# Will this change to a Trainium2 kernel pass its check?

The kernel runs 3 model parts in a row (bertl, olmo1, exaone) on the 8 cores of one Trainium2 chip. It is written with Tile and Bass and kept as a source tree under src/, which a build step joins into one file. The check builds it, runs it in the instruction-level simulator with the race detector on, and compares the outputs with a reference. The source before the change passes.

## The change

~~~diff
--- a/src/bertl/chain.py
+++ b/src/bertl/chain.py
@@ -1,4 +1,5 @@
 from src.bertl import attn, inp, mlp, norm, out, qkv
+from src.bertl.config import FT, KT
 from src.common.order import Step
 def chain(s):
     def step(name, run, cost, wait=0.0, **kw):
@@ -12,16 +13,16 @@
         step("sc1", lambda k, s: attn.scores(k, s, 1), 0.6, 0.7),
         step("own", inp.flip_own, 0.3),
         step("mix0", lambda k, s: attn.mix(k, s, 0), 1.6, 0.6),
-        step("mix1", lambda k, s: attn.mix(k, s, 1), 1.6, 3.5),
+        step("mix1", lambda k, s: attn.mix(k, s, 1), 1.6, 6.0),
         step("o", norm.project, 3.0, 0.8),
         step("ln1m", norm.ln1_mean, 0.4, 1.6),
         step("ln1v", norm.ln1_var, 0.4, 8.0),
-        step("up", mlp.up, 6.4, 0.6),
-        step("down", mlp.down, 6.4, 7.0),
+        *(step(f"up{m}", lambda k, s, m=m: mlp.up(k, s, m), 1.6, 0.6 if m == FT - 1 else 0.0, bulk=True) for m in range(FT)),
+        *(step(f"down{m}", lambda k, s, m=m: mlp.down(k, s, m), 0.8, 8.0 if m == KT - 1 else 0.0, bulk=True) for m in range(KT)),
         step("fold", norm.fold, 2.0, 1.4),
         step("ln2m", norm.ln2_mean, 0.4, 1.6),
         step("ln2v", norm.ln2_var, 0.4, 2.4),
     ]
 def tail(s):
-    return [Step(f"b.out.{s}", lambda k: out.out(k, s), 0.7, 0.0, needs=(f"b.ln2v.{s}",))]
+    return [Step(f"b.out.{s}", lambda k: out.out(k, s), 0.7, 0.0, needs=(f"b.ln2v.{s}", "o.u1.B"))]
 
--- a/src/bertl/inp.py
+++ b/src/bertl/inp.py
@@ -14,10 +14,10 @@
         out.append((t[c * OWN + HEAD : (c + 1) * OWN], tail[c]))
     return out
 def own(k):
-    x, pid = k.ins["bertl_x"], k.nc.scalar.partition_id()
-    k.nc.scalar.dma_start(out=k.sb["b.xo.B"][:], in_=x[bass.ds(pid * OWN + T, OWN), :])
-    k.nc.scalar.dma_start(out=k.sb["b.xo.A"][:HEAD, :], in_=x[bass.ds(pid * HEAD, HEAD), :])
-    k.nc.scalar.dma_start(out=k.sb["b.xo.A"][HEAD:, :], in_=x[bass.ds(pid * TAIL + CORES * HEAD, TAIL), :])
+    x, pid = k.ins["bertl_x"], k.nc.sync.partition_id()
+    k.nc.sync.dma_start(out=k.sb["b.xo.B"][:], in_=x[bass.ds(pid * OWN + T, OWN), :])
+    k.nc.sync.dma_start(out=k.sb["b.xo.A"][:HEAD, :], in_=x[bass.ds(pid * HEAD, HEAD), :])
+    k.nc.sync.dma_start(out=k.sb["b.xo.A"][HEAD:, :], in_=x[bass.ds(pid * TAIL + CORES * HEAD, TAIL), :])
 def flip(k, s):
     t, xT = k.sb[f"b.xtok.{s}"], k.sb[f"b.xT.{s}"]
     for kt in range(KT):
--- a/src/bertl/mlp.py
+++ b/src/bertl/mlp.py
@@ -2,18 +2,15 @@
 from src.common import exchange
 from src.common.types import ACT, P
 from src.common.vectors import column
-def up(k, s):
-    w, hid = k.sb["b.wup"], k.sb[f"b.hid.{s}"]
+def up(k, s, m):
+    w, hid, ps = k.sb["b.wup"], k.sb[f"b.hid.{s}"], k.bank("mlp", (CORES, OWN))
     hT = k.sb[f"b.hT.{s}"][:].rearrange("p c (k t) -> p c k t", k=KT)
-    for m in range(FT):
-        ps = k.bank("mlp", (CORES, OWN))
-        k.chain(ps[:], [(w[:, kt, m * P : (m + 1) * P], hT[:, :, kt, :]) for kt in range(KT)])
-        k.act(out=hid[:, m, :], in_=ps[:].rearrange("p c t -> p (c t)"), func=ACT.Gelu_apprx_tanh, bias=column(k, "bertl_b_up")[:, m : m + 1])
-def down(k, s):
-    w, hid = k.sb["b.wdn"], k.sb[f"b.hid.{s}"]
-    for m in range(KT):
-        ps = k.bank("mlp", (T,))
-        k.chain(ps[:], [(w[:, kt, m * P : (m + 1) * P], hid[:, kt, :]) for kt in range(FT)])
-        exchange.to_owners(k, k.sb[f"b.sendd.{s}"][:], ps[:], m, KT)
-    exchange.scatter(k, k.sb[f"b.recvd.{s}"][:], k.sb[f"b.sendd.{s}"][:], stream=s)
+    k.chain(ps[:], [(w[:, kt, m * P : (m + 1) * P], hT[:, :, kt, :]) for kt in range(KT)])
+    k.act(out=hid[:, m, :], in_=ps[:].rearrange("p c t -> p (c t)"), func=ACT.Gelu_apprx_tanh, bias=column(k, "bertl_b_up")[:, m : m + 1])
+def down(k, s, m):
+    w, hid, ps = k.sb["b.wdn"], k.sb[f"b.hid.{s}"], k.bank("mlp", (T,))
+    k.chain(ps[:], [(w[:, kt, m * P : (m + 1) * P], hid[:, kt, :]) for kt in range(FT)])
+    exchange.to_owners(k, k.sb[f"b.sendd.{s}"][:], ps[:], m, KT)
+    if m == KT - 1:
+        exchange.scatter(k, k.sb[f"b.recvd.{s}"][:], k.sb[f"b.sendd.{s}"][:], stream=s)
 
--- a/src/bertl/out.py
+++ b/src/bertl/out.py
@@ -11,8 +11,8 @@
     exchange.gather(k, buf[:, :, :], tok[:], "R p f -> S R p f", stream="out")
     dst = k.outs[0]
     if s == "B":
-        nc.scalar.dma_start(out=dst[T:, :], in_=buf[:, :, :].rearrange("c t d -> (c t) d"))
+        nc.sync.dma_start(out=dst[T:, :], in_=buf[:, :, :].rearrange("c t d -> (c t) d"))
     else:
-        nc.scalar.dma_start(out=dst[: CORES * HEAD, :].rearrange("(c t) d -> c t d", c=CORES), in_=buf[:, :HEAD, :])
-        nc.scalar.dma_start(out=dst[CORES * HEAD : T, :].rearrange("(c t) d -> c t d", c=CORES), in_=buf[:, HEAD:, :])
+        nc.sync.dma_start(out=dst[: CORES * HEAD, :].rearrange("(c t) d -> c t d", c=CORES), in_=buf[:, :HEAD, :])
+        nc.sync.dma_start(out=dst[CORES * HEAD : T, :].rearrange("(c t) d -> c t d", c=CORES), in_=buf[:, HEAD:, :])
 
--- a/src/bertl/plan.py
+++ b/src/bertl/plan.py
@@ -5,8 +5,8 @@
     out = [
         Buf("b.wqkv", (3, KT, P), BF, "start", both("b.v")),
         Buf("b.wo", (KT, KT * P), BF, "start", both("b.o")),
-        Buf("b.wup", (KT, FT * P), BF, "start", both("b.up")),
-        Buf("b.wdn", (FT, KT * P), BF, "start", both("b.down")),
+        Buf("b.wup", (KT, FT * P), BF, "start", both(f"b.up{FT - 1}")),
+        Buf("b.wdn", (FT, KT * P), BF, "start", both(f"b.down{KT - 1}")),
     ]
     for s in "AB":
         def add(name, free, dtype, first, last, rows=P):
@@ -26,16 +26,16 @@
         add("st", (6, 4), F32, "sc0", "sc1")
         add("mix", (T,), BF, "mix0", "o")
         add("recvm", (CORES, OWN), BF, "mix1", "o")
-        add("sendd", (CORES, KT * OWN), BF, "down", "fold")
-        add("recvd", (CORES, KT * OWN), BF, "down", "fold")
+        add("sendd", (CORES, KT * OWN), BF, "down0", "fold")
+        add("recvd", (CORES, KT * OWN), BF, f"down{KT - 1}", "fold")
         add("h", (KT, OWN), F32, "ln1v", "ln2m")
         add("c", (KT, OWN), F32, "ln1m", "ln2v")
         add("sq", (KT, OWN), BF, "ln1m", "ln2v")
         add("sums", (3, OWN), F32, "o", "ln2v")
-        add("hb", (KT * OWN,), BF, "ln1v", "up")
-        add("hT", (CORES, KT * OWN), BF, "ln1v", "up")
-        add("hid", (FT, T), BF, "up", "down")
-        add("y", (KT, OWN), BF, "ln2v", "o.fold." + s)
+        add("hb", (KT * OWN,), BF, "ln1v", f"up{FT - 1}")
+        add("hT", (CORES, KT * OWN), BF, "ln1v", f"up{FT - 1}")
+        add("hid", (FT, T), BF, "up0", f"down{KT - 1}")
+        out.append(Buf(f"b.y.{s}", (KT, OWN), BF, f"b.ln2v.{s}", (f"o.fold.{s}", f"b.out.{s}")))
         add("ytok", (KT * P,), BF, "out", "out", OWN)
     return out
 
--- a/src/common/exchange.py
+++ b/src/common/exchange.py
@@ -1,12 +1,15 @@
 from src.common.types import CORES, GROUP
+def send(k, dst, src, stream, **pattern):
+    if k.sent is not None:
+        k.tc.hold_ready_signals(GROUP, k.sent, stream=stream)
+    with k.tc.collective(replica_groups=GROUP, shared_outs=[dst], sems=1, stream=stream) as cc:
+        inc = cc.remote_dma_broadcast_einops(dst, src, remote_sem=cc.sems[0], **pattern)
+        k.sent = cc.last_trigger.ins
+        cc.wait_inc(cc.sems[0], inc, acquire=[dst])
 def gather(k, dst, src, pattern="R p f -> S p R f", stream=None):
-    with k.tc.collective(replica_groups=GROUP, shared_outs=[dst], sems=1, stream=stream) as cc:
-        inc = cc.remote_dma_broadcast_einops(dst, src, remote_sem=cc.sems[0], repeat=pattern)
-        cc.wait_inc(cc.sems[0], inc, acquire=[dst])
+    send(k, dst, src, stream, repeat=pattern)
 def scatter(k, dst, src, pattern="R p S f -> S p R f", stream=None):
-    with k.tc.collective(replica_groups=GROUP, shared_outs=[dst], sems=1, stream=stream) as cc:
-        inc = cc.remote_dma_broadcast_einops(dst, src, remote_sem=cc.sems[0], rearrange=pattern)
-        cc.wait_inc(cc.sems[0], inc, acquire=[dst])
+    send(k, dst, src, stream, rearrange=pattern)
 def to_owners(k, send, ps, m, kts):
     view = send.rearrange("p c (m t) -> p c m t", m=kts)
     k.copy(view[:, :, m, :], ps.rearrange("p (c t) -> p c t", c=CORES))
--- a/src/common/kit.py
+++ b/src/common/kit.py
@@ -6,10 +6,9 @@
     def __init__(self, tc, ins, outs, arena, banks):
         self.tc, self.nc, self.ins, self.outs = tc, tc.nc, ins, outs
         self.sb, self.banks, self.turn, self.first = arena, banks, 0, None
-        self.pid_v = self.nc.vector.partition_id()
         self.stream = Stream(self)
         self.held = {}
-        self.table = None
+        self.table = self.sent = None
     def bank(self, use, free, dtype=F32, rows=P):
         return self.banks.get(use, free, dtype, rows)
     def mm(self, out, lhsT, rhs, start, stop):
--- a/src/common/order.py
+++ b/src/common/order.py
@@ -1,5 +1,7 @@
-from dataclasses import dataclass, field
+from dataclasses import dataclass
 from concourse import mybir
+SHORT = 1.3
+SLACK = 0.4
 @dataclass
 class Step:
     name: str
@@ -7,7 +9,7 @@
     cost: float = 0.0
     wait: float = 0.0
     needs: tuple = ()
-    loads: list = field(default_factory=list)
+    bulk: bool = False
     start: float = 0.0
 def weave(chains, fillers=()):
     now, done, out = 0.0, {}, []
@@ -18,10 +20,18 @@
         can = []
         for n, c in enumerate(lists):
             if at[n] < len(c) and all(x in done for x in c[at[n]].needs):
-                ready = max([free[n]] + [done[x] for x in c[at[n]].needs])
-                can.append((max(ready, now), -left[n][at[n]], n))
-        now, _, n = min(can)
-        s = lists[n][at[n]]
+                s = c[at[n]]
+                ready = max([now, free[n]] + [done[x] for x in s.needs])
+                can.append((s.bulk or s.cost > SHORT or n >= len(chains), -left[n][at[n]], ready, n, s))
+        can.sort(key=lambda x: x[:2])
+        due = 1e9
+        for _, _, ready, n, s in can:
+            if ready <= now and (s.bulk or now + s.cost <= due + SLACK):
+                break
+            due = min(due, ready)
+        else:
+            now = min(x[2] for x in can if x[2] > now)
+            continue
         s.start, now = now, now + s.cost
         done[s.name] = free[n] = now + s.wait
         at[n] += 1
--- a/src/common/vectors.py
+++ b/src/common/vectors.py
@@ -9,7 +9,7 @@
     for n in names:
         v = k.ins[n]
         count = v.shape[0] // P
-        nc.scalar.dma_start(out=rows[at : at + count, :], in_=v.rearrange("(k p) -> k p", p=P))
+        nc.gpsimd.dma_start(out=rows[at : at + count, :], in_=v.rearrange("(k p) -> k p", p=P))
         k.vectors[n] = (at, count)
         at += count
     assert at <= P
--- a/src/exaone/load.py
+++ b/src/exaone/load.py
@@ -18,9 +18,9 @@
 def tables(k):
     nc, ins = k.nc, k.ins
     for i, n in enumerate(("g_qn", "g_kn")):
-        nc.scalar.dma_start(out=k.sb["e.gainh"][:, i, :], in_=ins[f"exaone_{n}"][:].partition_broadcast(B))
+        nc.gpsimd.dma_start(out=k.sb["e.gainh"][:, i, :], in_=ins[f"exaone_{n}"][:].partition_broadcast(B))
     for i, n in enumerate(("cos", "sin")):
-        nc.scalar.dma_start(out=k.sb["e.turn"][:, i, :], in_=ins[f"exaone_{n}"][0, :].partition_broadcast(B))
+        nc.gpsimd.dma_start(out=k.sb["e.turn"][:, i, :], in_=ins[f"exaone_{n}"][0, :].partition_broadcast(B))
     gain, h = k.sb["e.gain"], k.sb["e.gainh"]
     nc.gpsimd.tensor_copy(out=gain[:, :G, :], in_=h[:, 0:1, :].broadcast_to([B, G, HD]))
     nc.gpsimd.tensor_copy(out=gain[:, G:, :], in_=h[:, 1:, :])
--- a/src/exaone/out.py
+++ b/src/exaone/out.py
@@ -16,5 +16,5 @@
         for kt in range(8):
             k.flip(tr[:, kt * P : (kt + 1) * P], y2[:, half * 8 + kt, :])
         k.copy(tok[:, half * 8 * P : (half + 1) * 8 * P], tr[:])
-    k.nc.scalar.dma_start(out=k.outs[2][:, :], in_=tok[:])
+    k.nc.sync.dma_start(out=k.outs[2][:, :], in_=tok[:])
 
--- a/src/olmo1/chain.py
+++ b/src/olmo1/chain.py
@@ -23,8 +23,8 @@
     steps += [step(f"sc{h}", at(attn.scores, h), "sc", needs=sees(f"k{h}")) for h in range(HEADS)]
     steps += [step(f"mix{h}", at(attn.mix, h), "mix", needs=sees("v")) for h in range(HEADS)]
     steps += [step("o", oproj.oproj), step("fold", norm.fold), step("lnm", norm.ln_mean), step("lnv", norm.ln_var)]
-    steps += [step(f"{n}{m}", at(run, m), "gu") for m in range(FT) for n, run in (("g", mlp.gate), ("u", mlp.up))]
-    steps += [step(f"down{m}", at(mlp.down, m), "down", wait=(3.5, 12.0)[n] if m == KT - 1 else None) for m in range(KT)]
+    steps += [step(f"{n}{m}", at(run, m), "gu", bulk=True) for m in range(FT) for n, run in (("g", mlp.gate), ("u", mlp.up))]
+    steps += [step(f"down{m}", at(mlp.down, m), "down", wait=(3.5, 12.0)[n] if m == KT - 1 else None, bulk=True) for m in range(KT)]
     return steps + [step("out", out.out)]
 def tail(s):
     return [Step(f"o.tok.{s}", lambda k: out.tokens(k, s), COST["tok"]["AB".index(s)], needs=(f"o.out.{s}",))]
--- a/src/olmo1/load.py
+++ b/src/olmo1/load.py
@@ -16,7 +16,7 @@
     t = k.sb["o.rtok"]
     for i, n in enumerate(("cos", "sin")):
         src = k.ins[f"olmo1_{n}"].rearrange("(i p) e -> p i e", p=P)
-        k.nc.scalar.dma_start(out=t[:, :, i, :64], in_=src)
+        k.nc.gpsimd.dma_start(out=t[:, :, i, :64], in_=src)
 def tables(k):
     nc, t = k.nc, k.sb["o.rtok"]
     nc.vector.tensor_copy(out=t[:, :, :, 64:], in_=t[:, :, :, :64])
--- a/src/olmo1/out.py
+++ b/src/olmo1/out.py
@@ -17,5 +17,5 @@
     buf = nc.dram_tensor(f"y1_{s}", [CORES, own, KT * P], BF)
     exchange.gather(k, buf[:, :, :], tok[:], "R p f -> S R p f", stream="out")
     at = FIRST[s]
-    nc.scalar.dma_start(out=k.outs[1][at : at + TOKENS[s], :], in_=buf[:, :, :].rearrange("c t d -> (c t) d"))
+    nc.sync.dma_start(out=k.outs[1][at : at + TOKENS[s], :], in_=buf[:, :, :].rearrange("c t d -> (c t) d"))
 
--- a/src/schedule.py
+++ b/src/schedule.py
@@ -10,10 +10,10 @@
     "b.k.B": (3,),
     "b.o.B": (0, "o.fetch", "e.tables"),
     "b.o.A": (0, "e.kraw"),
-    "b.up.B": (2, "o.foldq"),
-    "b.up.A": (3, "o.foldk"),
-    "b.down.B": (3, "o.foldv"),
-    "b.down.A": (1,),
+    "b.up0.B": (2, "o.foldq"),
+    "b.up0.A": (3, "o.foldk"),
+    "b.down0.B": (3, "o.foldv"),
+    "b.down0.A": (1,),
     "o.q0.A": (2,),
     "o.q0.B": (2,),
     "o.sc0.B": (0, "e.wqkv"),
~~~

## Review

The diff changes Buf lifetimes in src/bertl/plan.py, splits the steps up and down in src/bertl/chain.py, and lets b.y live until both o.fold and b.out. Which lines of src define Buf, place the buffers, and read first and last step names?

~~~text
$ grep -rnE 'Buf\(|class Buf|arena|\.last|\.first|both\(|weave|pid_v|hold_ready|\.loads' src
src/olmo1/plan.py:1:from src.common.arena import Buf, both
src/olmo1/plan.py:10:            end = both(f"o.u{cut.stop // P - 1}")
src/olmo1/plan.py:12:            end = start["o.fold" + name[2:]] if name in ("w_q", "w_k", "w_v") else both("o.o" if name == "w_o" else f"o.down{cut.stop // P - 1}")
src/olmo1/plan.py:13:        out.append(Buf(buf, (rows[name], cut.stop - cut.start), BF, start[buf], end))
src/olmo1/plan.py:17:        Buf("o.wc", (KIN, 3, 2 * P), BF, start["o.foldq"], both("o.v")),
src/olmo1/plan.py:18:        Buf("o.ft", (2, 2 * P), F32, start["o.foldq"], start["o.foldv"]),
src/olmo1/plan.py:19:        Buf("o.rtok", (4, 2, P), BF, start["o.fetch"], "o.tables"),
src/olmo1/plan.py:20:        Buf("o.cos", (4 * P,), BF, "o.tables", both("o.k1")),
src/olmo1/plan.py:21:        Buf("o.sin", (4 * P,), BF, "o.tables", both("o.k1")),
src/olmo1/plan.py:22:        Buf("o.k", (2, 4 * P), BF, both("o.q0"), both("o.sc1")),
src/olmo1/plan.py:23:        Buf("o.v", (4, 2 * P), BF, both("o.v"), both("o.mix1")),
src/olmo1/plan.py:24:        Buf("o.xT", (CORES, KT * OWN["A"]), BF, "o.out.A", "e.norm"),
src/olmo1/plan.py:29:            out.append(Buf(f"o.{name}.{s}", free, dtype, f"o.{first}.{s}", f"o.{last}.{s}", rows))
src/main.py:4:from src.common.arena import Arena, Banks
src/main.py:15:        pool = stack.enter_context(tc.sbuf_pool(name="arena", bufs=1))
src/main.py:17:        arena = Arena(pool, schedule.bufs(order), [s.name for s in order])
src/main.py:18:        schedule.run(Kit(tc, ins, outs, arena, Banks(psum)), order)
src/bertl/plan.py:2:from src.common.arena import Buf, both
src/bertl/plan.py:6:        Buf("b.wqkv", (3, KT, P), BF, "start", both("b.v")),
src/bertl/plan.py:7:        Buf("b.wo", (KT, KT * P), BF, "start", both("b.o")),
src/bertl/plan.py:8:        Buf("b.wup", (KT, FT * P), BF, "start", both("b.up")),
src/bertl/plan.py:9:        Buf("b.wdn", (FT, KT * P), BF, "start", both("b.down")),
src/bertl/plan.py:14:            out.append(Buf(f"b.{name}.{s}", free, dtype, at(first), at(last), rows))
src/schedule.py:3:from src.common.order import Step, weave
src/schedule.py:29:    b_load.first(k)
src/schedule.py:41:    return [Step("start", begin)] + weave(chains, fillers) + [Step("end", lambda k: None)]
src/schedule.py:61:        e_load.loads(k)[name[2:]]()
src/schedule.py:65:            k.first = None
src/schedule.py:68:            k.stream.gate = k.first
src/common/kit.py:6:    def __init__(self, tc, ins, outs, arena, banks):
src/common/kit.py:8:        self.sb, self.banks, self.turn, self.first = arena, banks, 0, None
src/common/kit.py:9:        self.pid_v = self.nc.vector.partition_id()
src/common/kit.py:17:        self.first = self.first or i.ins
src/common/kit.py:26:        self.first = self.first or i.ins
src/common/arena.py:14:class Buf:
src/common/arena.py:24:def both(step):
src/common/arena.py:29:    span = {b.name: (min(at(b.first)), max(at(b.last))) for b in bufs}
src/common/order.py:12:def weave(chains, fillers=()):
src/common/consts.py:2:from src.common.arena import Buf
src/common/consts.py:7:        Buf("c.ident", (P,), BF, first, last),
(90 lines in all)
~~~

The grep put Buf, both and placement in src/common/arena.py, with spans from positions of first and last steps at line 29. How does that file place tiles, decide which bytes may be shared, and choose PSUM banks for k.bank?

~~~text
$ cat -n src/common/arena.py | sed -n '1,80p'
1	from dataclasses import dataclass
2	from src.common.types import BF, F32, P, SIZE, prod
3	LIMIT = 204 * 1024
4	BANK = 2048
5	BANKS = dict(
6	    sc=(0, 1, 2),
7	    tr=(3, 4),
8	    mm=(5, 6),
9	    st=(7,),
10	    mlp=(0, 1, 5, 6),
11	    ex=(2, 3),
12	)
13	@dataclass
14	class Buf:
15	    name: str
16	    free: tuple
17	    dtype: object
18	    first: object
19	    last: object
20	    rows: int = P
21	    @property
22	    def bytes(self):
23	        return -(-prod(self.free) * SIZE[self.dtype] // 64) * 64
24	def both(step):
25	    return f"{step}.A", f"{step}.B"
26	def place(bufs, steps):
27	    when = {s: i for i, s in enumerate(steps)}
28	    at = lambda x: [when[s] for s in ((x,) if isinstance(x, str) else x)]
29	    span = {b.name: (min(at(b.first)), max(at(b.last))) for b in bufs}
30	    assert len(span) == len(bufs), "a name is used twice"
31	    assert all(lo <= hi for lo, hi in span.values()), [n for n, (lo, hi) in span.items() if lo > hi]
32	    length = lambda b: span[b.name][1] - span[b.name][0]
33	    orders = (
34	        lambda b: (span[b.name][0], -b.bytes),
35	        lambda b: (-b.bytes * length(b), span[b.name][0]),
36	        lambda b: (-b.bytes, span[b.name][0]),
37	        lambda b: (-length(b), span[b.name][0]),
38	    )
39	    return min((fill(sorted(bufs, key=o), span) for o in orders), key=lambda x: x[0] > LIMIT)
40	def fill(bufs, span):
41	    done, out, top = [], {}, 0
42	    for b in bufs:
43	        lo, hi = span[b.name]
44	        at = 0
45	        for start, end in sorted((out[o.name], out[o.name] + o.bytes) for o in done if span[o.name][0] <= hi and lo <= span[o.name][1]):
46	            if at + b.bytes <= start:
47	                break
48	            at = max(at, end)
49	        out[b.name] = at
50	        top = max(top, at + b.bytes)
51	        done.append(b)
52	    return top, out
53	class Arena:
54	    def __init__(self, pool, bufs, steps):
55	        self.pool, self.bufs = pool, {b.name: b for b in bufs}
56	        (top, self.at), self.tiles = place(bufs, steps), {}
57	        assert top <= LIMIT, f"the plan takes {top} bytes"
58	    def __getitem__(self, name):
59	        if name not in self.tiles:
60	            b = self.bufs[name]
61	            self.tiles[name] = self.pool.tile([b.rows, *b.free], b.dtype, name=name.replace(".", "_"), offset=self.at[name])
62	        return self.tiles[name]
63	class Banks:
64	    def __init__(self, pool):
65	        self.pool, self.turn, self.count = pool, dict.fromkeys(BANKS, 0), 0
66	    def get(self, use, free, dtype=F32, rows=P):
67	        assert prod(free) * SIZE[dtype] <= BANK
68	        ring = BANKS[use]
69	        bank = ring[self.turn[use] % len(ring)]
70	        self.turn[use] += 1
71	        self.count += 1
72	        return self.pool.tile([rows, *free], dtype, name=f"{use}{bank}_{self.count}", offset=bank * BANK)
~~~

arena.py lines 41-52 share bytes only between disjoint step spans, while lines 66-72 hand out PSUM banks by rotating a ring with no check on the earlier tile. Since mlp rotates over banks 0, 1, 5 and 6, which steps in src take banks, and which use k.held across steps?

~~~text
$ grep -rnE 'k\.bank\(|held|banks\.get|turn\[' src
src/olmo1/norm.py:19:        ps = k.bank("mm", (KIN, own))
src/olmo1/mlp.py:10:    ps, w, at = k.bank("mlp", (CORES, OWN[s])), k.sb[f"o.w{n}{m // GCHUNK}"], m % GCHUNK * P
src/olmo1/mlp.py:14:    k.held["o.g", s] = half(k, s, "g", m)
src/olmo1/mlp.py:16:    gated.silu(k, k.sb[f"o.hid.{s}"][:, m, :], k.held.pop(("o.g", s)), half(k, s, "u", m), k.sb[f"o.t{m % 2}.{s}"][:])
src/olmo1/mlp.py:19:    ps = k.bank("mlp", (TOKENS[s],))
src/olmo1/attn.py:8:        ps = k.bank("sc", (4 * P,))
src/olmo1/attn.py:16:        tr = k.bank("tr", (4, P), BF)
src/olmo1/attn.py:20:    ps = k.bank("mm", (TOKENS[s],))
src/olmo1/load.py:24:        ps = k.bank("tr", (4, P), BF)
src/olmo1/qkv.py:15:    w, flat, ps = k.sb["o.wc"], k.sb[f"o.flat.{s}"], k.bank("mm", (TOKENS[s],))
src/olmo1/qkv.py:23:        ps = k.bank("mm", (2 * P,))
src/olmo1/out.py:13:        ps = k.bank("tr", (KIN * P,), BF, own)
src/olmo1/oproj.py:7:        ps = k.bank("mlp", (TOKENS[s],))
src/bertl/norm.py:12:    ps = k.held["b.z", s] = k.bank("mm", (KT, OWN))
src/bertl/norm.py:20:    norms.center(k, c, k.held.pop(("b.z", s))[:], sums, sq)
src/bertl/norm.py:30:    h, ps = k.sb[f"b.h.{s}"], k.bank("mm", (KT, OWN))
src/bertl/mlp.py:9:        ps = k.bank("mlp", (CORES, OWN))
src/bertl/mlp.py:15:        ps = k.bank("mlp", (T,))
src/bertl/attn.py:9:        ps = k.bank("sc", (T,))
src/bertl/attn.py:16:        tr = k.bank("tr", (3, P), BF)
src/bertl/attn.py:20:    ps = k.bank("mm", (T,))
src/bertl/inp.py:24:        ps = k.bank("tr", (T,), BF)
src/bertl/inp.py:29:    ps = k.bank("tr", (KT, OWN), BF)
src/bertl/qkv.py:5:    w, xT, ps = k.sb["b.wqkv"], k.sb[f"b.xT.{s}"], k.bank("mm", (T,))
src/bertl/qkv.py:15:    w, xT, ps = k.sb["b.wqkv"], k.sb[f"b.xT.{s}"], k.bank("mm", (3, P))
src/bertl/out.py:6:    ps = k.bank("tr", (KT * P,), BF, OWN)
src/common/kit.py:11:        self.held = {}
src/common/kit.py:14:        return self.banks.get(use, free, dtype, rows)
src/common/arena.py:69:        bank = ring[self.turn[use] % len(ring)]
src/common/arena.py:70:        self.turn[use] += 1
src/common/vectors.py:17:    ps = k.bank("tr", (P,), BF)
src/common/norms.py:16:    ps = k.bank("st", (t,))
src/common/norms.py:22:    ps = k.bank("st", (c.shape[2],))
src/exaone/mlp.py:5:    w, x, ps = k.sb[f"e.w{n}"], k.sb["e.x1b"], k.bank("ex", (FT, B))
src/exaone/mlp.py:13:    hid, w, ps = k.sb["e.hid"], k.sb["e.wd"], k.bank("ex", (KT, B))
src/exaone/attn.py:7:    tr = k.bank("tr", (G + 1, B), BF, HD)
src/exaone/attn.py:19:        ps = k.bank("st" if i == 2 else "ex", (width,), rows=ROWS)
src/exaone/attn.py:33:    tr = k.bank("tr", (ST, ROWS), BF)
src/exaone/attn.py:38:    ps = k.bank("st", (ROWS,), rows=B)
src/exaone/attn.py:42:    v, pT, out = k.sb["e.v"], k.sb["e.pT"], k.bank("ex", (B, G), rows=HD)
(46 lines in all)
~~~

That grep answered it: src/olmo1/mlp.py line 14 holds an mlp bank from gate to up, and src/bertl/norm.py lines 12 to 20 hold b.z on an mm bank. What chains, fillers, delays and needs does src/schedule.py feed to weave, which decides what falls between?

~~~text
$ cat -n src/schedule.py | sed -n '1,80p'
1	from src.bertl import chain as b, inp as b_inp, load as b_load, plan as b_plan
2	from src.common import consts, vectors
3	from src.common.order import Step, weave
4	from src.common.types import ENG
5	from src.exaone import chain as e, load as e_load, plan as e_plan
6	from src.exaone.config import VECTORS as E_VECTORS
7	from src.olmo1 import chain as o, fold as o_fold, load as o_load, plan as o_plan
8	from src.olmo1.config import VECTORS as O_VECTORS
9	EVENTS = {
10	    "b.k.B": (3,),
11	    "b.o.B": (0, "o.fetch", "e.tables"),
12	    "b.o.A": (0, "e.kraw"),
13	    "b.up.B": (2, "o.foldq"),
14	    "b.up.A": (3, "o.foldk"),
15	    "b.down.B": (3, "o.foldv"),
16	    "b.down.A": (1,),
17	    "o.q0.A": (2,),
18	    "o.q0.B": (2,),
19	    "o.sc0.B": (0, "e.wqkv"),
20	    "o.g0.A": (0, "e.wo"),
21	    "o.g2.B": (0, "e.v"),
22	    "o.g4.B": (0, "e.wg"),
23	    "o.g6.B": (0, "e.wu"),
24	    "o.down0.B": (0, "e.wd"),
25	}
26	def begin(k):
27	    names = [f"bertl_{n}" for n in b_load.VECTORS] + [f"olmo1_{n}" for n in O_VECTORS] + [f"exaone_{n}" for n in E_VECTORS]
28	    k.at_olmo1 = 0
29	    b_load.first(k)
30	    consts.build(k)
31	    vectors.load(k, names)
32	    b_inp.own(k)
33	def steps():
34	    flips = e.flips()
35	    flips[0].needs = ("b.o.A", "b.o.B")
36	    tables = o.tables()
37	    tables[0].needs = ("b.o.B",)
38	    fillers = [tables, flips, b.tail("A"), b.tail("B"), o.tail("A"), o.tail("B")]
39	    chains = [b.chain("A") + o.chain("A") + e.chain(), b.chain("B") + o.chain("B")]
40	    chains[1].insert(1, Step("vectors", vectors.flip, 0.2, 0.4))
41	    return [Step("start", begin)] + weave(chains, fillers) + [Step("end", lambda k: None)]
42	def starts(order):
43	    out, left = {}, o_load.chunks()
44	    for s in order:
45	        n, *names = EVENTS.get(s.name, (0,))
46	        out |= dict.fromkeys([c[0] for c in left[:n]] + names, s.name)
47	        left = left[n:]
48	    assert not left
49	    return out
50	def bufs(order):
51	    start = starts(order)
52	    return consts.bufs("start", "end") + vectors.bufs("start", "end") + b_plan.bufs() + o_plan.bufs(start) + e_plan.bufs(start)
53	def event(k, name):
54	    if name.startswith("o.fold"):
55	        o_fold.fold(k, name[-1])
56	    elif name == "o.fetch":
57	        o_load.fetch_tables(k)
58	    elif name == "e.tables":
59	        e_load.tables(k)
60	    else:
61	        e_load.loads(k)[name[2:]]()
62	def run(k, order):
63	    with k.tc.manual_schedule(engines={ENG.PE, ENG.Activation}):
64	        for s in order:
65	            k.first = None
66	            s.run(k)
67	            n, *names = EVENTS.get(s.name, (0,))
68	            k.stream.gate = k.first
69	            o_load.load(k, n)
70	            for x in names:
71	                event(k, x)
~~~

The earlier list shows g, u and down banks in src/olmo1/mlp.py sharing the mlp ring with src/bertl/mlp.py. The diff marks these olmo1 steps bulk. What costs, waits and needs does src/olmo1/chain.py give every step, so that the new order can be worked out by hand?

~~~text
$ cat -n src/olmo1/chain.py | sed -n '1,40p'
1	from src.common.order import Step
2	from src.olmo1 import attn, load, mlp, norm, oproj, out, qkv
3	from src.olmo1.config import FT, HEADS, KT
4	COST = dict(
5	    hnm=(0.4, 0.4), hnv=(0.4, 0.4), q=(1.1, 3.2), v=(1.2, 3.2), sc=(0.2, 0.8), mix=(0.4, 2.0), o=(2.2, 6.4),
6	    fold=(1.2, 3.4), lnm=(0.4, 0.5), lnv=(0.5, 0.9), gu=(1.1, 3.2), down=(0.55, 1.6), out=(1.2, 3.4), tok=(1.2, 1.4),
7	)
8	WAIT = dict(
9	    hnm=(1.4, 1.6), hnv=(5.0, 8.0), q=(0.0, 0.0), k=(1.8, 2.4), v=(0.2, 0.4), sc=(1.8, 2.4), mix=(0.5, 0.8), o=(4.0, 12.0),
10	    fold=(0.8, 1.6), lnm=(1.4, 2.6), lnv=(6.0, 13.0), gu=(0.0, 0.0), down=(0.0, 0.0), out=(6.0, 2.0), tok=(0.0, 0.0),
11	)
12	def chain(s):
13	    n = "AB".index(s)
14	    def step(name, run, key=None, wait=None, **kw):
15	        key = key or name
16	        return Step(f"o.{name}.{s}", lambda k: run(k, s), COST.get(key, COST["q"])[n], WAIT[key][n] if wait is None else wait, **kw)
17	    def at(run, i):
18	        return lambda k, s: run(k, s, i)
19	    steps = [step("hnm", norm.hn_mean), step("hnv", norm.hn_var)]
20	    steps += [step(f"{x}{h}", at(qkv.turned, (x, h)), "k" if x == "k" else "q", needs=("o.tables",)) for h in range(HEADS) for x in "qk"]
21	    steps += [step("v", qkv.v)]
22	    sees = (lambda x: (f"o.{x}.A",)) if s == "B" else (lambda x: ())
23	    steps += [step(f"sc{h}", at(attn.scores, h), "sc", needs=sees(f"k{h}")) for h in range(HEADS)]
24	    steps += [step(f"mix{h}", at(attn.mix, h), "mix", needs=sees("v")) for h in range(HEADS)]
25	    steps += [step("o", oproj.oproj), step("fold", norm.fold), step("lnm", norm.ln_mean), step("lnv", norm.ln_var)]
26	    steps += [step(f"{n}{m}", at(run, m), "gu") for m in range(FT) for n, run in (("g", mlp.gate), ("u", mlp.up))]
27	    steps += [step(f"down{m}", at(mlp.down, m), "down", wait=(3.5, 12.0)[n] if m == KT - 1 else None) for m in range(KT)]
28	    return steps + [step("out", out.out)]
29	def tail(s):
30	    return [Step(f"o.tok.{s}", lambda k: out.tokens(k, s), COST["tok"]["AB".index(s)], needs=(f"o.out.{s}",))]
31	def tables():
32	    return [Step("o.tables", load.tables, 0.6, 1.4)]
~~~

The diff replaces the choice rule of weave in src/common/order.py with bulk, SHORT and SLACK. What do the untouched lines of that file, namely the values left, free and lists, do around the replaced part?

~~~text
$ cat -n src/common/order.py | sed -n '1,40p'
1	from dataclasses import dataclass, field
2	from concourse import mybir
3	@dataclass
4	class Step:
5	    name: str
6	    run: object
7	    cost: float = 0.0
8	    wait: float = 0.0
9	    needs: tuple = ()
10	    loads: list = field(default_factory=list)
11	    start: float = 0.0
12	def weave(chains, fillers=()):
13	    now, done, out = 0.0, {}, []
14	    lists = [*chains, *fillers]
15	    at, free = [0] * len(lists), [0.0] * len(lists)
16	    left = [[sum(0.5 * s.cost + 2 * s.wait for s in c[i:]) if n < len(chains) else -1.0 - n for i in range(len(c))] for n, c in enumerate(lists)]
17	    while any(i < len(c) for i, c in zip(at, lists)):
18	        can = []
19	        for n, c in enumerate(lists):
20	            if at[n] < len(c) and all(x in done for x in c[at[n]].needs):
21	                ready = max([free[n]] + [done[x] for x in c[at[n]].needs])
22	                can.append((max(ready, now), -left[n][at[n]], n))
23	        now, _, n = min(can)
24	        s = lists[n][at[n]]
25	        s.start, now = now, now + s.cost
26	        done[s.name] = free[n] = now + s.wait
27	        at[n] += 1
28	        out.append(s)
29	    return out
30	def after(tc, inst, other, sync=True):
31	    kind = mybir.DependencyClass.Sync if sync else mybir.DependencyClass.NoSync
32	    tc.add_manual_dep(inst, other.name, mybir.DependencyInfo(kind, mybir.DependencyReason.DATA), reason="order")
~~~

The listings so far gave the olmo1 costs, the fillers and the old rule, where ready time ranks first. Open hazards: banks held by o.g and b.z, the SBUF spans, the k.sent hold order, and DMA queue moves. What costs, waits and needs does src/bertl/chain.py give, so that the order can be worked out?

~~~text
$ cat -n src/bertl/chain.py | sed -n '1,30p'
1	from src.bertl import attn, inp, mlp, norm, out, qkv
2	from src.common.order import Step
3	def chain(s):
4	    def step(name, run, cost, wait=0.0, **kw):
5	        return Step(f"b.{name}.{s}", lambda k: run(k, s), cost, wait, **kw)
6	    return [
7	        step("flip", inp.flip, 2.8, 0.6),
8	        step("q", qkv.q, 1.6, 0.6, needs=("vectors",)),
9	        step("k", qkv.key, 1.6, 0.6),
10	        step("sc0", lambda k, s: attn.scores(k, s, 0), 0.6),
11	        step("v", qkv.v, 1.6, 0.3),
12	        step("sc1", lambda k, s: attn.scores(k, s, 1), 0.6, 0.7),
13	        step("own", inp.flip_own, 0.3),
14	        step("mix0", lambda k, s: attn.mix(k, s, 0), 1.6, 0.6),
15	        step("mix1", lambda k, s: attn.mix(k, s, 1), 1.6, 3.5),
16	        step("o", norm.project, 3.0, 0.8),
17	        step("ln1m", norm.ln1_mean, 0.4, 1.6),
18	        step("ln1v", norm.ln1_var, 0.4, 8.0),
19	        step("up", mlp.up, 6.4, 0.6),
20	        step("down", mlp.down, 6.4, 7.0),
21	        step("fold", norm.fold, 2.0, 1.4),
22	        step("ln2m", norm.ln2_mean, 0.4, 1.6),
23	        step("ln2v", norm.ln2_var, 0.4, 2.4),
24	    ]
25	def tail(s):
26	    return [Step(f"b.out.{s}", lambda k: out.out(k, s), 0.7, 0.0, needs=(f"b.ln2v.{s}",))]
~~~

The values FT, KT and HEADS decide how many steps each chain has, and the exaone chain follows olmo1 on chain A in src/schedule.py line 39. What are those constants and the exaone step costs?

~~~text
$ grep -rnE '^ *(FT|KT|HEADS|KIN|OWN|TOKENS|FIRST|GCHUNK|T|HEAD|TAIL|[A-Z, ]+) = |Step\(|step\(|st\(' src
src/olmo1/chain.py:4:COST = dict(
src/olmo1/chain.py:8:WAIT = dict(
src/olmo1/chain.py:14:    def step(name, run, key=None, wait=None, **kw):
src/olmo1/chain.py:16:        return Step(f"o.{name}.{s}", lambda k: run(k, s), COST.get(key, COST["q"])[n], WAIT[key][n] if wait is None else wait, **kw)
src/olmo1/chain.py:19:    steps = [step("hnm", norm.hn_mean), step("hnv", norm.hn_var)]
src/olmo1/chain.py:20:    steps += [step(f"{x}{h}", at(qkv.turned, (x, h)), "k" if x == "k" else "q", needs=("o.tables",)) for h in range(HEADS) for x in "qk"]
src/olmo1/chain.py:21:    steps += [step("v", qkv.v)]
src/olmo1/chain.py:23:    steps += [step(f"sc{h}", at(attn.scores, h), "sc", needs=sees(f"k{h}")) for h in range(HEADS)]
src/olmo1/chain.py:24:    steps += [step(f"mix{h}", at(attn.mix, h), "mix", needs=sees("v")) for h in range(HEADS)]
src/olmo1/chain.py:25:    steps += [step("o", oproj.oproj), step("fold", norm.fold), step("lnm", norm.ln_mean), step("lnv", norm.ln_var)]
src/olmo1/chain.py:26:    steps += [step(f"{n}{m}", at(run, m), "gu") for m in range(FT) for n, run in (("g", mlp.gate), ("u", mlp.up))]
src/olmo1/chain.py:27:    steps += [step(f"down{m}", at(mlp.down, m), "down", wait=(3.5, 12.0)[n] if m == KT - 1 else None) for m in range(KT)]
src/olmo1/chain.py:28:    return steps + [step("out", out.out)]
src/olmo1/chain.py:30:    return [Step(f"o.tok.{s}", lambda k: out.tokens(k, s), COST["tok"]["AB".index(s)], needs=(f"o.out.{s}",))]
src/olmo1/chain.py:32:    return [Step("o.tables", load.tables, 0.6, 1.4)]
src/olmo1/norm.py:4:EPS = "c.eps6"
src/olmo1/config.py:1:KT = 16
src/olmo1/config.py:2:KIN = 8
src/olmo1/config.py:3:HEADS = 2
src/olmo1/config.py:4:FT = 8
src/olmo1/config.py:5:FIRST = dict(A=0, B=128)
src/olmo1/config.py:6:TOKENS = dict(A=128, B=384)
src/olmo1/config.py:7:OWN = dict(A=16, B=48)
src/olmo1/config.py:8:SCALE = 0.088388348
src/olmo1/config.py:9:GCHUNK, DCHUNK = 2, 4
src/olmo1/config.py:10:SHARDS = dict(w_q=(None, 8), w_k=(None, 8), w_v=(None, 8), w_o=(8, None), w_gate=(None, 8), w_up=(None, 8), w_down=(8, None))
src/olmo1/config.py:11:VECTORS = ["g_a", "g_m"]
src/main.py:8:ALL = ("core_a", "core_b", "hbm")
src/main.py:9:LAYERS = dict(bertl=BERTL, olmo1=OLMO1, exaone=EXAONE)
src/bertl/chain.py:4:    def step(name, run, cost, wait=0.0, **kw):
src/bertl/chain.py:5:        return Step(f"b.{name}.{s}", lambda k: run(k, s), cost, wait, **kw)
src/bertl/chain.py:7:        step("flip", inp.flip, 2.8, 0.6),
src/bertl/chain.py:8:        step("q", qkv.q, 1.6, 0.6, needs=("vectors",)),
src/bertl/chain.py:9:        step("k", qkv.key, 1.6, 0.6),
src/bertl/chain.py:10:        step("sc0", lambda k, s: attn.scores(k, s, 0), 0.6),
src/bertl/chain.py:11:        step("v", qkv.v, 1.6, 0.3),
src/bertl/chain.py:12:        step("sc1", lambda k, s: attn.scores(k, s, 1), 0.6, 0.7),
src/bertl/chain.py:13:        step("own", inp.flip_own, 0.3),
src/bertl/chain.py:14:        step("mix0", lambda k, s: attn.mix(k, s, 0), 1.6, 0.6),
src/bertl/chain.py:15:        step("mix1", lambda k, s: attn.mix(k, s, 1), 1.6, 3.5),
(118 lines in all)
~~~

The constants came out (olmo1 FT 8, KT 16, HEADS 2), but 118 matches were cut at 40, so the exaone costs did not show. Chain A ends with them, and weave's ranking counts them. What costs and waits does src/exaone/chain.py list?

~~~text
$ grep -rnE . src/exaone/chain.py
1:from src.common.order import Step
2:from src.exaone import attn, cache, mlp, oproj, out, qkv
3:from src.exaone.config import PAIRS
4:def chain():
5:    last = f"e.flip{PAIRS - 1}"
6:    return [
7:        Step("e.qkv", qkv.qkv, 3.3, 5.0),
8:        Step("e.qT", attn.queries, 0.4, 0.8),
9:        Step("e.sc", attn.scores, 4.5, 3.6, needs=(last,)),
10:        Step("e.pT", attn.flip, 0.7, 0.7),
11:        Step("e.mix", attn.mix, 5.0, 3.2),
12:        Step("e.o", oproj.oproj, 1.1, 3.0),
13:        Step("e.norm", oproj.norm, 0.4, 3.0),
14:        Step("e.gu", mlp.gate_up, 3.6, 1.4),
15:        Step("e.down", mlp.down, 1.8, 6.0),
16:        Step("e.fold", out.fold, 0.9, 0.8),
17:        Step("e.norm2", out.norm, 0.4, 2.6),
18:        Step("e.out", out.out, 1.0),
19:    ]
20:def flips():
21:    return [Step(f"e.flip{j}", lambda k, j=j: cache.flip(k, j), 0.6, 1.0) for j in range(PAIRS)]
~~~

Those lines gave the exaone sum: 23.1 of cost and 30.1 of wait, so 71.75 in weave's ranking. Worked by hand, the new rule likely puts o.sc0.B between o.g0.A and o.u0.A while o.g is held. How many sc banks does src/olmo1/attn.py take in one score step for stream B?

~~~text
$ cat -n src/olmo1/attn.py | sed -n '1,30p'
1	from src.common import softmax
2	from src.common.types import BF, P
3	from src.olmo1.config import FIRST, SCALE, TOKENS
4	def scores(k, s, h):
5	    q, key, st = k.sb[f"o.q.{s}"], k.sb["o.k"], k.sb[f"o.st.{s}"]
6	    for i in range(TOKENS[s] // P):
7	        n = FIRST[s] + (i + 1) * P
8	        ps = k.bank("sc", (4 * P,))
9	        k.mm(ps[:, :n], q[:, h, i * P : (i + 1) * P], key[:, h, :n], True, False)
10	        k.mm(ps[:, n - P : n], k.sb["c.ident"][:], k.sb["c.causal"][:], False, True)
11	        softmax.rows(k, k.sb[f"o.p{h}{i}.{s}"][:, :n], ps[:, :n], st[:, h * 3 + i, :], SCALE)
12	def mix(k, s, h):
13	    v, pT, base, tiles = k.sb["o.v"], k.sb[f"o.pT{h}.{s}"], FIRST[s] // P, TOKENS[s] // P
14	    for i in range(tiles):
15	        keys = base + i + 1
16	        tr = k.bank("tr", (4, P), BF)
17	        for j in range(keys):
18	            k.flip(tr[:, j, :], k.sb[f"o.p{h}{i}.{s}"][:, j * P : (j + 1) * P])
19	        k.copy(pT[:, :keys, i * P : (i + 1) * P], tr[:, :keys, :])
20	    ps = k.bank("mm", (TOKENS[s],))
21	    for j in range(base + tiles):
22	        first = max(0, j - base) * P
23	        k.mm(ps[:, first:], v[:, j, h * P : (h + 1) * P], pT[:, j, first:], j == 0, j == base + tiles - 1)
24	    k.copy(k.sb[f"o.mix.{s}"][:, h, :], ps[:])
~~~

The bank lists at src/common/arena.py lines 6 and 10 share banks 0 and 1 between sc and mlp, and line 72 passes a fixed offset to pool.tile. What do the library's tile pools do when a new tile is asked for at an offset where an older tile is still to be read?

~~~text
$ grep -rnE 'offset.*(overlap|release|alias|tile)|(overlap|release|alias).*offset|def release|released|after release|use.after' lib/concourse
(library or docs, not printed)
~~~

The loop at src/olmo1/attn.py lines 6 to 8 takes three sc banks for B (384 over 128), so banks 0, 1 and 2. The library grep showed tile_rust.pyi lines 75, 101 and 174 naming release, without the rule. What do the docs say of a slot taken while its older tile still has readers?

~~~text
$ grep -rnE '[Dd]eadlock|offset=|overlap.*tile|tile.*overlap|releas.*tile|tile.*releas|slot.*wait|manual_schedule|stale' docs
(library or docs, not printed)
~~~

The docs grep answered it in programming-models/02-tile.md: line 48 makes a first write wait for earlier users of those bytes, and line 206 says that, under a fixed written order, the compile ends in a deadlock if an instruction needs a slot freed only by a later one on the same engine. Does the changed kernel stop there? The k.sent hold, the DMA queue moves and the SBUF total were not read and stay open.

## Verdict

1. The change rewrites weave: a short step of a main chain (cost at most 1.3, not bulk, no filler) now ranks before bulk steps, and olmo1 g and u become bulk. Before, the earliest ready time ranked first.
2. src/olmo1/mlp.py line 14 keeps the gate's PSUM bank in k.held until line 16 reads it. Banks.get (arena.py lines 66-72) rotates without looking at held tiles. Banks 0 and 1 are in both sc and mlp (lines 6 and 10), and 5 and 6 in mm and mlp. Step order was the protection.
3. After g0.A, sc0.B (0.8, short) outranks u0.A.
4. sc0.B takes three sc banks (attn.py lines 6-8): 0, 1 and 2. g0.A likely holds bank 0: 24 bertl mlp takes plus likely 16 in o.A. Later, mix0.B or o.B, with larger remainders, can likely also enter a pair.
5. Tile makes sc0.B's matmul on that bank wait for the silu in u0.A. schedule.py line 63 fixes the PE and Activation orders, with sc0.B's instructions first, so the waits likely form a cycle.
6. b.z: likely safe, as down0.B likely takes bank 0. b.y's span covers both o.fold and b.out. Open: k.sent, the queue moves, and SBUF total. The bank cycle weighs most.

Forecast: deadlock.

## The check

~~~text
tile_stack_bertl_olmo1_exaone.py: 45 modules, 1217 lines
E   concourse.bass_interp.DeadlockException: Deadlock detected!
E   Tile e_wg_2701 (needed by I-3747, InstRemoteWaitInc from src/common/stream.py:10) is waiting for a slot of tag 'offset=0 bytes=16384 bufs=1 align_bytes=32' of pool 'arena' (bufs=1); all of that tag's slots are held by e_kT_1014.
E   Tile sc0_144_1747 (needed by I-1748, InstMatmult from src/common/kit.py:15) is waiting for a slot of tag 'offset=0 bytes=2048 bufs=1 align_bytes=32' of pool 'banks' (bufs=1); all of that tag's slots are held by mlp0_142_1715.
E   If the tiles on a line above must be live at the same time, raise bufs= for their tag or give some of them another tag.
E   If tiles on the same bytes must be live at the same time, give one of them other bytes, for example with offset= or a larger ring window.
Core 0 deadlocked waiting for tile slot e_wg_2701 (space=SB, bytes=2097152, tag=Some("offset=0 bytes=16384 bufs=1 align_bytes=32_arena_95")) in I-3747
Core 0 deadlocked waiting for tile slot sc0_144_1747 (space=PSUM, bytes=262144, tag=Some("offset=0 bytes=2048 bufs=1 align_bytes=32_banks_98")) in I-1748
(cores stuck: [0]; every core's waits and its program are in check.log)
1 failed
~~~

## Finding the cause

The check printed a build deadlock: sc0_144_1747, needed by I-1748, waits for bank 0, held by mlp0_142_1715; the pair predicted for g0.A and sc0.B is likely but not yet named. Which instructions, by source line, does check.log connect with these two tiles?

~~~text
$ grep -rnE 'mlp0_142|sc0_144|mlp1_14|I-174[0-9]|I-171[0-9]|e_kT_1014' check.log
2:Core 0, ins I-1749, InstMatmult from src/common/kit.py:15 deadlocked waiting for instruction I-1748, InstMatmult from src/common/kit.py:15 to start in instruction I-1749
3:Core 0, ins I-1751, InstTensorReduce from src/common/softmax.py:4 deadlocked waiting for instruction I-1749, InstMatmult from src/common/kit.py:15 to complete in instruction I-1751
4:Core 0, ins I-1751, InstTensorReduce from src/common/softmax.py:4 deadlocked waiting for instruction I-1748, InstMatmult from src/common/kit.py:15 to complete in instruction I-1751
7:Core 0, ins I-1753, InstActivation from src/common/kit.py:31 deadlocked waiting for instruction I-1749, InstMatmult from src/common/kit.py:15 to complete in instruction I-1753
12:Core 0, ins I-1757, InstMatmult from src/common/kit.py:15 deadlocked waiting for instruction I-1749, InstMatmult from src/common/kit.py:15 to start in instruction I-1757
110:Core 0, ins I-1841, InstMatmult from src/common/kit.py:15 deadlocked waiting for instruction I-1748, InstMatmult from src/common/kit.py:15 to start in instruction I-1841
112:Core 0, ins I-1842, InstMatmult from src/common/kit.py:15 deadlocked waiting for instruction I-1748, InstMatmult from src/common/kit.py:15 to start in instruction I-1842
116:Core 0, ins I-1844, InstTensorReduce from src/common/softmax.py:4 deadlocked waiting for instruction I-1748, InstMatmult from src/common/kit.py:15 to start in instruction I-1844
122:Core 0, ins I-1846, InstActivation from src/common/kit.py:31 deadlocked waiting for instruction I-1748, InstMatmult from src/common/kit.py:15 to start in instruction I-1846
7385:Core 0, ins I-3615, BassTilePoolBoundary (release boundary of pool banks) from src/main.py:14 deadlocked waiting for instruction I-1749, InstMatmult from src/common/kit.py:15 to complete in instruction I-3615
7950:Core 0, ins I-3615, BassTilePoolBoundary (release boundary of pool banks) from src/main.py:14 deadlocked waiting for instruction I-1748, InstMatmult from src/common/kit.py:15 to complete in instruction I-3615
8927:Core 0, ins I-3616, BassTilePoolBoundary (release boundary of pool arena) from src/main.py:14 deadlocked waiting for instruction I-1749, InstMatmult from src/common/kit.py:15 to complete in instruction I-3616
9522:Core 0, ins I-3616, BassTilePoolBoundary (release boundary of pool arena) from src/main.py:14 deadlocked waiting for instruction I-1748, InstMatmult from src/common/kit.py:15 to complete in instruction I-3616
10509:Core 0, ins I-3768, BassTileRelease from test_sim_stack_bertl_olmo1_exaone.py::865 deadlocked waiting for instruction I-1749, InstMatmult from src/common/kit.py:15 to complete in instruction I-3768
10587:Core 0, ins I-3775, BassTileRelease from test_sim_stack_bertl_olmo1_exaone.py::865 deadlocked waiting for instruction I-1749, InstMatmult from src/common/kit.py:15 to complete in instruction I-3775
[cut]
~~~

The bank is held between line 14 and line 16 of src/olmo1/mlp.py. What does that file show of when the gate tile is read, and how many mlp banks does one half take?

~~~text
$ cat -n src/olmo1/mlp.py | sed -n '1,30p'
1	from src.common import exchange, gated
2	from src.common.types import CORES, P
3	from src.olmo1.config import DCHUNK, FT, GCHUNK, KT, OWN, TOKENS
4	def half(k, s, n, m):
5	    h2 = k.sb[f"o.h2.{s}"][:].rearrange("p c (k t) -> p c k t", k=KT)
6	    if s == "A":
7	        if (n, m) == ("g", 0):
8	            exchange.side_by_side(k, k.sb["o.h2k.A"][:], k.sb["o.h2.A"][:], 4)
9	        h2 = k.sb["o.h2k.A"][:].rearrange("p k (c t) -> p c k t", c=CORES)
10	    ps, w, at = k.bank("mlp", (CORES, OWN[s])), k.sb[f"o.w{n}{m // GCHUNK}"], m % GCHUNK * P
11	    k.chain(ps[:], [(w[:, kt, at : at + P], h2[:, :, kt, :]) for kt in range(KT)])
12	    return ps[:].rearrange("p c t -> p (c t)")
13	def gate(k, s, m):
14	    k.held["o.g", s] = half(k, s, "g", m)
15	def up(k, s, m):
16	    gated.silu(k, k.sb[f"o.hid.{s}"][:, m, :], k.held.pop(("o.g", s)), half(k, s, "u", m), k.sb[f"o.t{m % 2}.{s}"][:])
17	def down(k, s, m):
18	    hid, send = k.sb[f"o.hid.{s}"], k.sb[f"o.sendd.{s}"]
19	    ps = k.bank("mlp", (TOKENS[s],))
20	    w, at = k.sb[f"o.wd{m // DCHUNK}"], m % DCHUNK * P
21	    k.chain(ps[:], [(w[:, kt, at : at + P], hid[:, kt, :]) for kt in range(FT)])
22	    exchange.to_owners(k, send[:], ps[:], m, KT)
23	    if m == KT - 1:
24	        exchange.scatter(k, k.sb[f"o.recvd.{s}"][:], send[:], stream=s)
~~~

A patch can touch the ranking in weave. What are the exact lines of the changed src/common/order.py?

~~~text
$ cat -n src/common/order.py | sed -n '1,50p'
1	from dataclasses import dataclass
2	from concourse import mybir
3	SHORT = 1.3
4	SLACK = 0.4
5	@dataclass
6	class Step:
7	    name: str
8	    run: object
9	    cost: float = 0.0
10	    wait: float = 0.0
11	    needs: tuple = ()
12	    bulk: bool = False
13	    start: float = 0.0
14	def weave(chains, fillers=()):
15	    now, done, out = 0.0, {}, []
16	    lists = [*chains, *fillers]
17	    at, free = [0] * len(lists), [0.0] * len(lists)
18	    left = [[sum(0.5 * s.cost + 2 * s.wait for s in c[i:]) if n < len(chains) else -1.0 - n for i in range(len(c))] for n, c in enumerate(lists)]
19	    while any(i < len(c) for i, c in zip(at, lists)):
20	        can = []
21	        for n, c in enumerate(lists):
22	            if at[n] < len(c) and all(x in done for x in c[at[n]].needs):
23	                s = c[at[n]]
24	                ready = max([now, free[n]] + [done[x] for x in s.needs])
25	                can.append((s.bulk or s.cost > SHORT or n >= len(chains), -left[n][at[n]], ready, n, s))
26	        can.sort(key=lambda x: x[:2])
27	        due = 1e9
28	        for _, _, ready, n, s in can:
29	            if ready <= now and (s.bulk or now + s.cost <= due + SLACK):
30	                break
31	            due = min(due, ready)
32	        else:
33	            now = min(x[2] for x in can if x[2] > now)
34	            continue
35	        s.start, now = now, now + s.cost
36	        done[s.name] = free[n] = now + s.wait
37	        at[n] += 1
38	        out.append(s)
39	    return out
40	def after(tc, inst, other, sync=True):
41	    kind = mybir.DependencyClass.Sync if sync else mybir.DependencyClass.NoSync
42	    tc.add_manual_dep(inst, other.name, mybir.DependencyInfo(kind, mybir.DependencyReason.DATA), reason="order")
~~~

The log shows I-1748 as a PE matmul on o_k and o_q_B, thus a score step of B, with only I-1740 and I-1716 as unsynchronised predecessors. The read confirmed one held mlp bank per gate. Do the gated.py instructions come before or after I-1748?

~~~text
$ grep -rnE '(_142_|_143_|_144_|I-17[34][0-9]:|silu|gated\.py)' check.log
58:Core 0, ins I-1792, InstTensorTensor from src/common/gated.py:4 deadlocked waiting for instruction I-1791, InstActivation from src/common/kit.py:31 to complete in instruction I-1792
59:Core 0, ins I-1792, InstTensorTensor from src/common/gated.py:4 deadlocked waiting for instruction I-1788, InstMatmult from src/common/kit.py:15 to complete in instruction I-1792
60:Core 0, ins I-1792, InstTensorTensor from src/common/gated.py:4 deadlocked waiting for instruction I-1757, InstMatmult from src/common/kit.py:15 to start in instruction I-1792
95:Core 0, ins I-1829, InstTensorTensor from src/common/gated.py:4 deadlocked waiting for instruction I-1826, InstMatmult from src/common/kit.py:15 to complete in instruction I-1829
96:Core 0, ins I-1829, InstTensorTensor from src/common/gated.py:4 deadlocked waiting for instruction I-1828, InstActivation from src/common/kit.py:31 to complete in instruction I-1829
209:Core 0, ins I-1893, InstActivation from src/common/kit.py:31 deadlocked waiting for instruction I-1792, InstTensorTensor from src/common/gated.py:4 to complete in instruction I-1893
212:Core 0, ins I-1894, InstTensorTensor from src/common/gated.py:4 deadlocked waiting for instruction I-1893, InstActivation from src/common/kit.py:31 to complete in instruction I-1894
213:Core 0, ins I-1894, InstTensorTensor from src/common/gated.py:4 deadlocked waiting for instruction I-1891, InstMatmult from src/common/kit.py:15 to complete in instruction I-1894
214:Core 0, ins I-1894, InstTensorTensor from src/common/gated.py:4 deadlocked waiting for instruction I-1850, InstMatmult from src/common/kit.py:15 to start in instruction I-1894
339:Core 0, ins I-1952, InstActivation from src/common/kit.py:31 deadlocked waiting for instruction I-1829, InstTensorTensor from src/common/gated.py:4 to complete in instruction I-1952
342:Core 0, ins I-1953, InstTensorTensor from src/common/gated.py:4 deadlocked waiting for instruction I-1951, InstMatmult from src/common/kit.py:15 to complete in instruction I-1953
343:Core 0, ins I-1953, InstTensorTensor from src/common/gated.py:4 deadlocked waiting for instruction I-1952, InstActivation from src/common/kit.py:31 to complete in instruction I-1953
344:Core 0, ins I-1953, InstTensorTensor from src/common/gated.py:4 deadlocked waiting for instruction I-1811, InstMatmult from src/common/kit.py:15 to start in instruction I-1953
686:Core 0, ins I-2081, InstActivation from src/common/kit.py:31 deadlocked waiting for instruction I-1894, InstTensorTensor from src/common/gated.py:4 to complete in instruction I-2081
691:Core 0, ins I-2082, InstTensorTensor from src/common/gated.py:4 deadlocked waiting for instruction I-2080, InstMatmult from src/common/kit.py:15 to complete in instruction I-2082
692:Core 0, ins I-2082, InstTensorTensor from src/common/gated.py:4 deadlocked waiting for instruction I-2081, InstActivation from src/common/kit.py:31 to complete in instruction I-2082
[cut]
~~~

A patch that keeps gate and up adjacent leaves other holders alone. Do lines of src/olmo1 or src/common name o.g or o.u steps in EVENTS, plans or needs that must keep their names?

~~~text
$ grep -rnE 'o\.[gu][0-9{]|"o\.u|GCHUNK|bulk' src
src/olmo1/chain.py:26:    steps += [step(f"{n}{m}", at(run, m), "gu", bulk=True) for m in range(FT) for n, run in (("g", mlp.gate), ("u", mlp.up))]
src/olmo1/chain.py:27:    steps += [step(f"down{m}", at(mlp.down, m), "down", wait=(3.5, 12.0)[n] if m == KT - 1 else None, bulk=True) for m in range(KT)]
src/olmo1/config.py:9:GCHUNK, DCHUNK = 2, 4
src/olmo1/mlp.py:3:from src.olmo1.config import DCHUNK, FT, GCHUNK, KT, OWN, TOKENS
src/olmo1/mlp.py:10:    ps, w, at = k.bank("mlp", (CORES, OWN[s])), k.sb[f"o.w{n}{m // GCHUNK}"], m % GCHUNK * P
src/olmo1/plan.py:10:            end = both(f"o.u{cut.stop // P - 1}")
src/olmo1/load.py:2:from src.olmo1.config import DCHUNK, FT, GCHUNK, KT
src/olmo1/load.py:7:    for c in range(FT // GCHUNK):
src/olmo1/load.py:8:        cut = slice(c * GCHUNK * P, (c + 1) * GCHUNK * P)
src/bertl/chain.py:20:        *(step(f"up{m}", lambda k, s, m=m: mlp.up(k, s, m), 1.6, 0.6 if m == FT - 1 else 0.0, bulk=True) for m in range(FT)),
src/bertl/chain.py:21:        *(step(f"down{m}", lambda k, s, m=m: mlp.down(k, s, m), 0.8, 8.0 if m == KT - 1 else 0.0, bulk=True) for m in range(KT)),
src/bertl/chain.py:27:    return [Step(f"b.out.{s}", lambda k: out.out(k, s), 0.7, 0.0, needs=(f"b.ln2v.{s}", "o.u1.B"))]
src/schedule.py:20:    "o.g0.A": (0, "e.wo"),
src/schedule.py:21:    "o.g2.B": (0, "e.v"),
src/schedule.py:22:    "o.g4.B": (0, "e.wg"),
src/schedule.py:23:    "o.g6.B": (0, "e.wu"),
src/common/order.py:12:    bulk: bool = False
src/common/order.py:25:                can.append((s.bulk or s.cost > SHORT or n >= len(chains), -left[n][at[n]], ready, n, s))
src/common/order.py:29:            if ready <= now and (s.bulk or now + s.cost <= due + SLACK):
~~~

The printed part of the log did not show lines I-1732 to I-1747, but the first gated.py instruction printed is I-1792, after I-1748; and apart from src/olmo1/chain.py line 26, which forms the names, only src/olmo1/plan.py, bertl/chain.py and src/schedule.py lines carry g or u step names. Does keeping each up step directly behind its gate, names unchanged, let the build pass?

The message names sc0_144_1747, first written by matmul I-1748 (reads o_k and o_q_B), waiting for PSUM offset 0, held by mlp0_142_1715. That tile is likely the gate of o.g0.A: src/olmo1/mlp.py line 14 keeps it until the silu of line 16, and the first gated.py instruction printed, I-1792, comes after I-1748. Banks 0 and 1 stand in both rings of src/common/arena.py, lines 6 and 10. The score matmul waits for the silu's read of the gate. The silu, likely activation I-1791, is written after the score step's activation I-1753 on Activation, whose order src/schedule.py line 63 fixes, and I-1753 waits for matmul I-1749, which waits for I-1748. In src/common/order.py line 25 ranks the short step o.sc0.B ahead of the now bulk o.u0.A, so it lands between gate and up. The e_wg line is likely a consequence, since PE stops earlier.

~~~diff
--- a/src/common/order.py
+++ b/src/common/order.py
@@ -10,6 +10,7 @@
     wait: float = 0.0
     needs: tuple = ()
     bulk: bool = False
+    joined: bool = False
     start: float = 0.0
 def weave(chains, fillers=()):
     now, done, out = 0.0, {}, []
@@ -22,7 +23,7 @@
             if at[n] < len(c) and all(x in done for x in c[at[n]].needs):
                 s = c[at[n]]
                 ready = max([now, free[n]] + [done[x] for x in s.needs])
-                can.append((s.bulk or s.cost > SHORT or n >= len(chains), -left[n][at[n]], ready, n, s))
+                can.append((-1 if s.joined else s.bulk or s.cost > SHORT or n >= len(chains), -left[n][at[n]], ready, n, s))
         can.sort(key=lambda x: x[:2])
         due = 1e9
         for _, _, ready, n, s in can:
--- a/src/olmo1/chain.py
+++ b/src/olmo1/chain.py
@@ -23,7 +23,7 @@
     steps += [step(f"sc{h}", at(attn.scores, h), "sc", needs=sees(f"k{h}")) for h in range(HEADS)]
     steps += [step(f"mix{h}", at(attn.mix, h), "mix", needs=sees("v")) for h in range(HEADS)]
     steps += [step("o", oproj.oproj), step("fold", norm.fold), step("lnm", norm.ln_mean), step("lnv", norm.ln_var)]
-    steps += [step(f"{n}{m}", at(run, m), "gu", bulk=True) for m in range(FT) for n, run in (("g", mlp.gate), ("u", mlp.up))]
+    steps += [step(f"{n}{m}", at(run, m), "gu", bulk=True, joined=n == "u") for m in range(FT) for n, run in (("g", mlp.gate), ("u", mlp.up))]
     steps += [step(f"down{m}", at(mlp.down, m), "down", wait=(3.5, 12.0)[n] if m == KT - 1 else None, bulk=True) for m in range(KT)]
     return steps + [step("out", out.out)]
 def tail(s):
~~~

Each olmo1 up step follows its gate at once, since the gate has no wait and the joined step ranks first. No other bank is then taken between them, so the PSUM cycle should go. The build and the comparison likely pass; the e_wg wait likely goes too.

~~~text
tile_stack_bertl_olmo1_exaone.py: 45 modules, 1218 lines
Relative error of output 0 in the simulator: 3.108e-03
Relative error of output 1 in the simulator: 5.667e-03
Relative error of output 2 in the simulator: 8.544e-03
1 passed
~~~

The fix was run again with one part left out at a time (lines of the changed kernel):
- src/common/order.py:13: needed; without it: E   TypeError: common_order__Step.__init__() got an unexpected keyword argument 'joined'
- src/common/order.py:25: needed; without it: E   concourse.bass_interp.DeadlockException: Deadlock detected!
- src/olmo1/chain.py:26: needed; without it: E   concourse.bass_interp.DeadlockException: Deadlock detected!

## Why

In src/olmo1/mlp.py gate keeps its PSUM tile in k.held (line 14) until up passes it to gated.silu (line 16). In src/common/arena.py the sc and mlp rings share banks 0 and 1. The changed ranking in src/common/order.py likely put o.sc0.B between o.g0.A and o.u0.A: the build stopped with sc0_144_1747 waiting for the slot of mlp0_142_1715, likely that gate. The silu likely stands behind I-1753 in the Activation order fixed by src/schedule.py line 63, and I-1753 waits through I-1749 for I-1748, the matmul that needs the slot. Ranking each up step first passed; without order.py line 25 or chain.py line 26 the deadlock returned. No run isolates the engine order or the e_wg wait. Here a score step that needed the held gate's bank before its up step stopped the build, and pairs kept adjacent passed.

Read before the verdict: src/common/arena.py:1-80, src/schedule.py:1-80, src/olmo1/chain.py:1-40, src/common/order.py:1-40, src/bertl/chain.py:1-30, src/olmo1/attn.py:1-30.
